# Will this change to a Trainium2 kernel pass its check?

The kernel runs 3 model parts in a row (beit, dsv2, gptneo) on the 8 cores of one Trainium2 chip. It is written with Tile and Bass and kept as a source tree under src/, which a build step joins into one file. The check builds it, runs it in the instruction-level simulator with the race detector on, and compares the outputs with a reference. The source before the change passes.

## The change

~~~diff
--- a/src/beit/finish.py
+++ b/src/beit/finish.py
@@ -15,5 +15,5 @@
     sb, (group, own) = env.sb, place(t)
     every = sb["dsv2.hT"][:, :, :, own] if group == 0 else sb["beit.y0_all"][:]
     to = env.outs[0][t * 128 : (t + 1) * 128, :]
-    return output.rows(env, every, sb[f"beit.y_flat{t % 2}"], sb[f"beit.y_rows{t % 2}"], to)
+    return output.rows(env, every, sb[f"beit.y_flat{t % 2}"], sb[f"beit.y_rows{t}"], to)
 
--- a/src/beit/plan.py
+++ b/src/beit/plan.py
@@ -29,12 +29,12 @@
     Buf("beit.w_down", (MT, D), BF, "start", "dsv2.hand"),
     *(Buf(f"beit.part{t}", (D,), BF, "beit.ffn", "dsv2.hand") for t in range(TT)),
     *(Buf(f"beit.yT{g}", (KT, (b - a) * SHARE), BF, "beit.ffn", "dsv2.experts") for g, (a, b) in enumerate(GROUPS)),
-    *(Buf(f"beit.y_flat{i}", (KT, 128), BF, "dsv2.experts", "neo.cache") for i in range(2)),
-    *(Buf(f"beit.y_rows{i}", (D,), BF, "dsv2.experts", "neo.cache") for i in range(2)),
+    *(Buf(f"beit.y_flat{i}", (KT, 128), BF, "dsv2.attention", "dsv2.norm") for i in range(2)),
+    *(Buf(f"beit.y_rows{t}", (D,), BF, "dsv2.attention", "dsv2.norm") for t in range(TT)),
     Buf("beit.mix_all", (TT, 128), BF, "beit.qkv", "dsv2.hand"),
     *(Buf(f"beit.h2T_all{t}", (8, KT, SHARE), BF, "beit.qkv", "dsv2.hand") for t in range(TT)),
     Buf("beit.parts", (TT, D), BF, "beit.qkv", "dsv2.hand"),
-    Buf("beit.y0_all", (8, KT, SHARE), BF, "dsv2.attention", "dsv2.experts"),
+    Buf("beit.y0_all", (8, KT, SHARE), BF, "dsv2.attention", "dsv2.norm"),
 ]
 LANDING_LATE = ("beit.y0_all",)
 LANDING = ("beit.mix_all", *(f"beit.h2T_all{t}" for t in range(TT)), "beit.parts")
--- a/src/common/output.py
+++ b/src/common/output.py
@@ -7,10 +7,12 @@
     nc.vector.tensor_copy(order[:, :, :half], every[:, :, :half])
     nc.scalar.copy(order[:, :, half:], every[:, :, half:])
     yield
-    for j in range(0, blocks, 8):
+    yield from turned(env, lambda j: flat[:, j, :], out, to)
+def turned(env, columns, out, to):
+    for j in range(0, out.shape[1] // 128, 8):
         ps = env.ps.take(TURN, (8, 128), BF)
         for i in range(8):
-            nc.tensor.transpose(ps[:, i, :], flat[:, j + i, :], env.k["eye"])
+            env.nc.tensor.transpose(ps[:, i, :], columns(j + i), env.k["eye"])
         env.evac.copy(out[:, j * 128 : (j + 8) * 128], ps[:].rearrange("p j f -> p (j f)"))
         yield
     env.store(to, out[:])
--- a/src/dsv2/finish.py
+++ b/src/dsv2/finish.py
@@ -4,11 +4,13 @@
 def run(env, a):
     nc, sb, y = env.nc, env.sb, env.sb[f"dsv2.yT{a}"]
     ps = reduce.columns(env, sb["dsv2.parts"][:, a], KT)
-    nc.vector.tensor_tensor(y[:], ps[:], sb["dsv2.x2T"][:, a], ALU.add)
-    env.ex.gather(sb[f"dsv2.y_all{a}"][:], y[:], "R p j t -> S p R j t")
+    nc.vector.tensor_tensor(y[:].rearrange("p t j -> p j t"), ps[:], sb["dsv2.x2T"][:, a], ALU.add)
+    env.ex.gather(everyone(env, a), y[:], "R p t j -> S p R t j")
     yield
+def everyone(env, a):
+    return env.sb[f"dsv2.h2T_all{a}"][:].rearrange("p r j t -> p r (j t)").rearrange("p r (t j) -> p r t j", j=KT)
 def rows(env, a):
-    sb = env.sb
     to = env.outs[1][a * 128 : (a + 1) * 128, :]
-    return output.rows(env, sb[f"dsv2.y_all{a}"][:], sb[f"dsv2.y_flat{a}"], sb[f"dsv2.y_rows{a % 2}"], to)
+    tokens = everyone(env, a).rearrange("p r t j -> p (r t) j")
+    return output.turned(env, lambda j: tokens[:, :, j], env.sb[f"dsv2.y_rows{a % 2}"], to)
 
--- a/src/dsv2/plan.py
+++ b/src/dsv2/plan.py
@@ -40,17 +40,15 @@
     *(Buf(f"dsv2.{n}{i}", (128,), BF, "dsv2.experts", "neo.attention") for n in ("silu", "lifted") for i in range(3)),
     *(Buf(f"dsv2.hid{a}", (MT, 128), BF, "dsv2.experts", "neo.last" if a == 1 else LAST[a]) for a in range(TT)),
     Buf("dsv2.w_down", (MT, D), BF, "dsv2.experts", "neo.attention"),
-    *(Buf(f"dsv2.yT{a}", (KT, SHARE), BF, "dsv2.experts", "end") for a in range(TT)),
-    *(Buf(f"dsv2.y_flat{a}", (KT, 128), BF, "neo.last", "end") for a in range(TT)),
+    *(Buf(f"dsv2.yT{a}", (SHARE, KT), BF, "dsv2.experts", "end") for a in range(TT)),
     *(Buf(f"dsv2.y_rows{i}", (D,), BF, "neo.last", "end") for i in range(2)),
-    Buf("dsv2.hT", (8, KH, OWN), BF, "beit.qkv", "dsv2.experts"),
+    Buf("dsv2.hT", (8, KH, OWN), BF, "beit.qkv", "dsv2.norm"),
     Buf("dsv2.latT", (8, BLOCKS, OWN), BF, "beit.qkv", "dsv2.attention"),
-    *(Buf(f"dsv2.y_all{a}", (8, KT, SHARE), BF, "dsv2.attention", "end") for a in range(TT)),
     Buf("dsv2.parts", (TT, D), BF, "dsv2.attention", "end"),
-    *(Buf(f"dsv2.h2T_all{a}", (8, KT, SHARE), BF, "dsv2.attention", LAST[a]) for a in range(TT)),
+    *(Buf(f"dsv2.h2T_all{a}", (8, KT, SHARE), BF, "dsv2.attention", "end") for a in range(TT)),
 ]
 HANDED = ("dsv2.hT", "dsv2.latT")
-LANDING = ("dsv2.parts", *(f"dsv2.y_all{a}" for a in range(TT)), *(f"dsv2.h2T_all{a}" for a in range(TT)))
+LANDING = ("dsv2.parts", *(f"dsv2.h2T_all{a}" for a in range(TT)))
 def loads(env):
     ins = env.ins
     whole = lambda tile: tile[:]
--- a/src/gptneo/norm.py
+++ b/src/gptneo/norm.py
@@ -1,7 +1,8 @@
 from src.common import norms
+from src.dsv2.finish import everyone
 from src.gptneo.config import B, EPS
 def rows_before(env):
-    return env.sb["dsv2.y_all2"][:, 7]
+    return everyone(env, 2)[:, 7].rearrange("p t j -> p j t")
 def run(env):
     env.vec.turn("neo")
     x = rows_before(env)
--- a/src/gptneo/plan.py
+++ b/src/gptneo/plan.py
@@ -7,9 +7,9 @@
     *vectors.bufs("neo", VECTORS, "neo.attention", "dsv2.attention"),
     Buf("neo.k_past", (B, HEADS, DH), BF, "dsv2.experts", "neo.attention"),
     Buf("neo.kT", (HEADS, B, PAST), BF, "neo.attention", "neo.attention"),
-    *(Buf(f"neo.w_{n}", (KT, HEADS * DH), BF, "neo.cache", "neo.attention") for n in "qkv"),
-    Buf("neo.v_past", (B, HEADS, DH), BF, "neo.last", "neo.attention"),
-    Buf("neo.w_o", (HEADS, D), BF, "neo.cache", "neo.attention"),
+    *(Buf(f"neo.w_{n}", (KT, HEADS * DH), BF, "dsv2.experts", "neo.attention") for n in "qkv"),
+    Buf("neo.v_past", (B, HEADS, DH), BF, "dsv2.experts", "neo.attention"),
+    Buf("neo.w_o", (HEADS, D), BF, "dsv2.experts", "neo.attention"),
     Buf("neo.b_o", (QUARTER,), BF, "dsv2.attention", "end"),
     Buf("neo.hT", (KT, B), BF, "neo.cache", "neo.attention"),
     Buf("neo.q", (PAIRS,), BF, "neo.attention", "neo.attention"),
@@ -34,9 +34,9 @@
     cache = lambda ap: ap.rearrange("b h r e -> r b h e")
     out = [load._replace(at="w4") for load in vectors.loads("neo", VECTORS, ins)]
     out += [Load("neo.k_past", whole, cache(ins["gptneo_k_past"][:, :, :, :]), at="w5")]
-    out += [Load(f"neo.w_{n}", whole, blocks(ins[f"gptneo_w_{n}"][:, :])) for n in "qkv"]
-    out.append(Load("neo.v_past", whole, cache(ins["gptneo_v_past"][:, :, :, :])))
-    out.append(Load("neo.w_o", whole, blocks(ins["gptneo_w_o"][:, :])))
+    out += [Load(f"neo.w_{n}", whole, blocks(ins[f"gptneo_w_{n}"][:, :]), at="w5") for n in "qkv"]
+    out.append(Load("neo.v_past", whole, cache(ins["gptneo_v_past"][:, :, :, :]), at="w5"))
+    out.append(Load("neo.w_o", whole, blocks(ins["gptneo_w_o"][:, :]), at="w5"))
     for c in range(4):
         quarter = ins["gptneo_b_o"][c * QUARTER : (c + 1) * QUARTER]
         out.append(Load("neo.b_o", lambda tile, c=c: tile[32 * c : 32 * c + B], quarter.partition_broadcast(B), at="w4"))
--- a/src/schedule.py
+++ b/src/schedule.py
@@ -70,63 +70,74 @@
     env.phase("dsv2.attention")
     landing = [env.sb[n] for n in (*beit_plan.LANDING_LATE, *dsv2_plan.LANDING, *neo_plan.LANDING)]
     with env.ex.open("dsv2", landing, 14):
-        norms_left = second_attention(env)
-        last_attention(env, *experts(env, norms_left))
+        last_attention(env, experts(env, second_attention(env)))
 def second_attention(env):
     stages = (dsv2_query.run, dsv2_lift.run, dsv2_attention.run, dsv2_project.run, dsv2_project.norm)
     Q, L, A, P, N = ([stage(env, a) for a in range(3)] for stage in stages)
+    first = [beit_finish.rows(env, t) for t in range(4)]
+    beit_finish.send_first(env)
+    steps(*first[1:])
     steps(*Q)
     steps(L[0], Q[0], A[0])
     env.stream.issue("w4", env.marks["dsv2.lift"])
-    steps(L[1], A[0], L[2], A[0], Q[2], P[0], A[2], Q[1], A[2], A[1], A[2])
+    steps(L[1], A[0], L[2], A[0], Q[2], P[0], A[2], Q[1], first[1], A[2], A[1], first[2], A[2])
     env.phase("dsv2.norm")
-    steps(N[0], A[1], N[0])
+    steps(first[0], N[0], A[1], N[0])
     env.tc.no_sync_barrier()
-    steps(P[2], A[1], P[1])
+    steps(P[2], first[3], A[1], first[0], P[1])
+    run_all(*first)
     return N
 def experts(env, N):
     stages = (dsv2_experts.up, dsv2_experts.down, dsv2_finish.run)
     U, D, F = ((lambda a, *columns, stage=stage: stage(env, a, *columns)) for stage in stages)
+    barrier = env.tc.no_sync_barrier
     env.phase("dsv2.experts")
     run_all(U(0, range(0, 2)))
     steps(N[2])
-    env.tc.no_sync_barrier()
+    barrier()
     run_all(U(0, range(2, 4)), N[2])
-    env.tc.no_sync_barrier()
+    barrier()
     env.stream.issue("w5", env.marks["dsv2.norm.last"])
-    run_all(U(0, range(4, 7)), N[1])
-    beit_finish.send_first(env)
-    first = [beit_finish.rows(env, t) for t in range(4)]
-    steps(first[1], first[2])
-    run_all(U(2), D(0))
+    run_all(U(0, range(4, 6)))
+    steps(N[1])
+    barrier()
+    run_all(U(0, range(6, 7)), N[1])
+    barrier()
+    run_all(U(2), D(2))
+    dsv2_experts.send(env, 2)
+    run_all(D(0))
     dsv2_experts.send(env, 0)
-    steps(first[1], first[2])
-    steps(first[1], first[2], first[3], first[0])
-    run_all(D(2))
-    dsv2_experts.send(env, 2)
-    run_all(first[3], first[0])
-    env.phase("neo.cache", env.marks["dsv2_up2"])
+    barrier()
+    env.phase("neo.cache")
+    run_all(F(2))
+    barrier()
+    run_all(U(1, range(0, 4)))
+    barrier()
+    norm = neo_norm.run(env)
     run_all(F(0))
-    env.tc.no_sync_barrier()
-    run_all(U(1), F(2))
-    norms.load_tables(env, env.marks["dsv2_up1"])
+    steps(norm, norm)
+    barrier()
+    run_all(U(1, range(4, 6)))
+    norms.load_tables(env, env.marks["dsv2_up1.last"])
+    steps(norm)
+    barrier()
+    run_all(U(1, range(6, 7)))
+    barrier()
+    norms.load_tables(env, env.marks["dsv2_up1.last"])
     env.phase("neo.last")
-    second = [dsv2_finish.rows(env, a) for a in range(3)]
-    steps(second[0])
-    run_all(D(1))
+    run_all(norm, D(1))
     dsv2_experts.send(env, 1)
-    return second, F(1)
-def last_attention(env, second, finish):
+    return F(1)
+def last_attention(env, finish):
+    rows = [dsv2_finish.rows(env, a) for a in range(3)]
     env.phase("neo.attention")
-    run_all(second[0])
-    weave(neo_norm.run(env), neo_cache.run(env))
+    run_all(neo_cache.run(env), neo_qkv.run(env))
     attention = neo_attention.run(env)
-    run_all(neo_qkv.run(env))
     steps(attention, attention)
     run_all(finish, attention, neo_project.run(env), neo_finish.base(env))
-    run_all(second[2])
+    run_all(rows[2], rows[0])
     env.tc.no_sync_barrier()
-    run_all(second[1], neo_finish.run(env))
+    run_all(rows[1], neo_finish.run(env))
 def run(env):
     with env.tc.manual_schedule(engines={ENG.PE, ENG.Pool}):
         first_half(env)
~~~

## Review

The diff splits output.rows in src/common/output.py into rows and a new generator turned, and writes env.nc for nc in the loop that moves. What do lines 1 to 25 of that file show about the names nc, half and blocks, and about the copies and the transposes?

~~~text
$ cat -n src/common/output.py | sed -n '1,25p'
1	from src.common.banks import TURN
2	from src.common.types import BF
3	def rows(env, every, flat, out, to):
4	    nc, blocks = env.nc, flat.shape[1]
5	    order = flat[:].rearrange("p j (r t) -> p r j t", r=8)
6	    half = blocks // 2
7	    nc.vector.tensor_copy(order[:, :, :half], every[:, :, :half])
8	    nc.scalar.copy(order[:, :, half:], every[:, :, half:])
9	    yield
10	    for j in range(0, blocks, 8):
11	        ps = env.ps.take(TURN, (8, 128), BF)
12	        for i in range(8):
13	            nc.tensor.transpose(ps[:, i, :], flat[:, j + i, :], env.k["eye"])
14	        env.evac.copy(out[:, j * 128 : (j + 8) * 128], ps[:].rearrange("p j f -> p (j f)"))
15	        yield
16	    env.store(to, out[:])
~~~

Lines 3 to 16 show one copy step, then one step per eight blocks on TURN, then a store; nc, blocks and half are locals of rows, and in the diff turned uses env.nc and the width of out instead. From the schedule hunk: where do steps and run_all in src/schedule.py come from, and what precedes second_attention?

~~~text
$ cat -n src/schedule.py | sed -n '1,80p'
1	from src.beit import attention as beit_attention
2	from src.beit import ffn as beit_ffn
3	from src.beit import finish as beit_finish
4	from src.beit import norm as beit_norm
5	from src.beit import plan as beit_plan
6	from src.beit import project as beit_project
7	from src.beit import qkv as beit_qkv
8	from src.beit.config import ORDER
9	from src.common import norms, warm
10	from src.common.order import pipeline, steps, weave
11	from src.common.order import run as run_all
12	from src.common.types import ENG
13	from src.dsv2 import attention as dsv2_attention
14	from src.dsv2 import experts as dsv2_experts
15	from src.dsv2 import finish as dsv2_finish
16	from src.dsv2 import fold as dsv2_fold
17	from src.dsv2 import hand as dsv2_hand
18	from src.dsv2 import lift as dsv2_lift
19	from src.dsv2 import plan as dsv2_plan
20	from src.dsv2 import project as dsv2_project
21	from src.dsv2 import query as dsv2_query
22	from src.gptneo import attention as neo_attention
23	from src.gptneo import cache as neo_cache
24	from src.gptneo import finish as neo_finish
25	from src.gptneo import norm as neo_norm
26	from src.gptneo import plan as neo_plan
27	from src.gptneo import project as neo_project
28	from src.gptneo import qkv as neo_qkv
29	PHASES = [
30	    "start", "beit.qkv", "beit.attention", "beit.ffn", "dsv2.hand", "dsv2.attention", "dsv2.norm",
31	    "dsv2.experts", "neo.cache", "neo.last", "neo.attention", "end",
32	]
33	def first_half(env):
34	    env.phase("start")
35	    norms.load_tables(env)
36	    warm.spin(env, 34)
37	    env.stream.issue("s1")
38	    env.load_own([*beit_plan.own_loads(env), *dsv2_plan.own_loads(env)])
39	    env.stream.issue("s2")
40	    env.stream.issue("small")
41	    env.phase("beit.qkv")
42	    with env.ex.open("beit", [env.sb[n] for n in (*beit_plan.LANDING, *dsv2_plan.HANDED)], 14):
43	        weave(beit_norm.run(env), beit_qkv.run(env))
44	        env.phase("beit.attention")
45	        env.stream.issue("s3")
46	        attention = [beit_attention.run(env, t) for t in ORDER]
47	        next(attention[0])
48	        beit_qkv.values(env)
49	        pipeline(attention)
50	        beit_norm.own(env)
51	        beit_project.fold_bias(env)
52	        warm.spin(env, 6)
53	        run_all(beit_project.run(env, 0), beit_project.run(env, 1))
54	        env.tc.no_sync_barrier()
55	        env.phase("beit.ffn")
56	        env.vec.turn("dsv2")
57	        dsv2_fold.tables(env)
58	        dsv2_fold.run(env)
59	        U = lambda t: beit_ffn.run(env, t)
60	        F = lambda t: beit_finish.run(env, t)
61	        warm.spin(env, 4)
62	        pipeline([U(1), U(2), U(3)])
63	        env.stream.issue("w2", env.marks["beit.up1"])
64	        env.phase("dsv2.hand")
65	        weave(F(1), U(0))
66	        norms.load_tables(env, env.marks["beit.up0.last"])
67	        run_all(F(2), F(3), dsv2_hand.run(env), F(0))
68	        warm.spin(env, 8)
69	def second_half(env):
70	    env.phase("dsv2.attention")
71	    landing = [env.sb[n] for n in (*beit_plan.LANDING_LATE, *dsv2_plan.LANDING, *neo_plan.LANDING)]
72	    with env.ex.open("dsv2", landing, 14):
73	        norms_left = second_attention(env)
74	        last_attention(env, *experts(env, norms_left))
75	def second_attention(env):
76	    stages = (dsv2_query.run, dsv2_lift.run, dsv2_attention.run, dsv2_project.run, dsv2_project.norm)
77	    Q, L, A, P, N = ([stage(env, a) for a in range(3)] for stage in stages)
78	    steps(*Q)
79	    steps(L[0], Q[0], A[0])
80	    env.stream.issue("w4", env.marks["dsv2.lift"])
~~~

From the diff, which sets h2T_all to live until end and receives y in it: who reads or writes h2T_all, y_all, yT, y_flat, y_rows, y0_all and hT over src, and where are marks used?

~~~text
$ grep -rnE 'h2T_all|y_all|yT|y_flat|y_rows|y0_all|dsv2\.hT|marks\[' src
src/gptneo/norm.py:4:    return env.sb["dsv2.y_all2"][:, 7]
src/schedule.py:63:        env.stream.issue("w2", env.marks["beit.up1"])
src/schedule.py:66:        norms.load_tables(env, env.marks["beit.up0.last"])
src/schedule.py:80:    env.stream.issue("w4", env.marks["dsv2.lift"])
src/schedule.py:96:    env.stream.issue("w5", env.marks["dsv2.norm.last"])
src/schedule.py:108:    env.phase("neo.cache", env.marks["dsv2_up2"])
src/schedule.py:112:    norms.load_tables(env, env.marks["dsv2_up1"])
src/common/env.py:9:        self.marks[f"{name}.last"] = inst
src/beit/project.py:38:        env.ex.gather(sb[f"beit.h2T_all{t}"][:], sb[f"beit.h2T{t}"][:], "R p j t -> S p R j t")
src/beit/plan.py:31:    *(Buf(f"beit.yT{g}", (KT, (b - a) * SHARE), BF, "beit.ffn", "dsv2.experts") for g, (a, b) in enumerate(GROUPS)),
src/beit/plan.py:32:    *(Buf(f"beit.y_flat{i}", (KT, 128), BF, "dsv2.experts", "neo.cache") for i in range(2)),
src/beit/plan.py:33:    *(Buf(f"beit.y_rows{i}", (D,), BF, "dsv2.experts", "neo.cache") for i in range(2)),
src/beit/plan.py:35:    *(Buf(f"beit.h2T_all{t}", (8, KT, SHARE), BF, "beit.qkv", "dsv2.hand") for t in range(TT)),
src/beit/plan.py:37:    Buf("beit.y0_all", (8, KT, SHARE), BF, "dsv2.attention", "dsv2.experts"),
src/beit/plan.py:39:LANDING_LATE = ("beit.y0_all",)
src/beit/plan.py:40:LANDING = ("beit.mix_all", *(f"beit.h2T_all{t}" for t in range(TT)), "beit.parts")
src/beit/finish.py:10:    nc.vector.tensor_tensor(sb[f"beit.yT{group}"][:, :, own], y[:], sb["beit.base_m"][:, :, t * SHARE : (t + 1) * SHARE], ALU.add)
src/beit/finish.py:13:    env.ex.gather(env.sb["beit.y0_all"][:], env.sb["beit.yT1"][:], "R p j t -> S p R j t")
src/beit/finish.py:16:    every = sb["dsv2.hT"][:, :, :, own] if group == 0 else sb["beit.y0_all"][:]
src/beit/finish.py:18:    return output.rows(env, every, sb[f"beit.y_flat{t % 2}"], sb[f"beit.y_rows{t % 2}"], to)
src/beit/ffn.py:12:    acts = sb[f"beit.h2T_all{t}"]
src/dsv2/experts.py:7:    sb, here, acts = env.sb, slice(a * 128, (a + 1) * 128), env.sb[f"dsv2.h2T_all{a}"]
src/dsv2/query.py:12:        accumulate(nc, ps[:, m, :], [(w[:, j, m * 128 : (m + 1) * 128], sb["dsv2.hT"][:, :, j, own]) for j in range(KH)])
src/dsv2/hand.py:10:    y, out = sb["beit.yT0"], sb["dsv2.latT_own"]
src/dsv2/hand.py:12:    env.ex.gather(sb["dsv2.hT"][:], y[:], "R p j t -> S p R j t")
src/dsv2/project.py:15:    y = sb["beit.yT0"][:, :, a * SHARE : (a + 1) * SHARE].unsqueeze(1).to_broadcast([128, 2, KH, SHARE])
src/dsv2/project.py:22:    env.ex.gather(sb[f"dsv2.h2T_all{a}"][:], sb["dsv2.h2T"][:, a], "R p j t -> S p R j t")
src/dsv2/plan.py:43:    *(Buf(f"dsv2.yT{a}", (KT, SHARE), BF, "dsv2.experts", "end") for a in range(TT)),
src/dsv2/plan.py:44:    *(Buf(f"dsv2.y_flat{a}", (KT, 128), BF, "neo.last", "end") for a in range(TT)),
src/dsv2/plan.py:45:    *(Buf(f"dsv2.y_rows{i}", (D,), BF, "neo.last", "end") for i in range(2)),
src/dsv2/plan.py:46:    Buf("dsv2.hT", (8, KH, OWN), BF, "beit.qkv", "dsv2.experts"),
src/dsv2/plan.py:48:    *(Buf(f"dsv2.y_all{a}", (8, KT, SHARE), BF, "dsv2.attention", "end") for a in range(TT)),
src/dsv2/plan.py:50:    *(Buf(f"dsv2.h2T_all{a}", (8, KT, SHARE), BF, "dsv2.attention", LAST[a]) for a in range(TT)),
src/dsv2/plan.py:52:HANDED = ("dsv2.hT", "dsv2.latT")
src/dsv2/plan.py:53:LANDING = ("dsv2.parts", *(f"dsv2.y_all{a}" for a in range(TT)), *(f"dsv2.h2T_all{a}" for a in range(TT)))
src/dsv2/finish.py:5:    nc, sb, y = env.nc, env.sb, env.sb[f"dsv2.yT{a}"]
src/dsv2/finish.py:8:    env.ex.gather(sb[f"dsv2.y_all{a}"][:], y[:], "R p j t -> S p R j t")
src/dsv2/finish.py:13:    return output.rows(env, sb[f"dsv2.y_all{a}"][:], sb[f"dsv2.y_flat{a}"], sb[f"dsv2.y_rows{a % 2}"], to)
~~~

Hazards so far: y_flat1 shared by rows 1 and 3 while steps(*first[1:]) begins both; y arriving in h2T_all while it is read; memory for the earlier neo weights; TURN banks; barrier order and w5 loads. From the imports at schedule lines 10 and 11, what does each call of steps and run advance?

~~~text
$ grep -rnE '.*' src/common/order.py
1:from concourse import mybir
2:SYNC, LATER = (
3:    mybir.DependencyInfo(c, mybir.DependencyReason.DATA) for c in (mybir.DependencyClass.Sync, mybir.DependencyClass.NoSync)
4:)
5:def after(tc, late, early, info=SYNC):
6:    tc.add_manual_dep(late, getattr(early.ins, "name", None) or early.name, info)
7:def run(*threads):
8:    for thread in threads:
9:        for _ in thread:
10:            pass
11:def steps(*threads):
12:    for thread in threads:
13:        next(thread, None)
14:def pipeline(threads, lag=1):
15:    active, threads, step = [], list(threads), 0
16:    while active or threads:
17:        if threads and step % lag == 0:
18:            active.insert(0, threads.pop(0))
19:        active = [t for t in active if next(t, active) is not active]
20:        step += 1
21:def weave(*threads):
22:    active = list(threads)
23:    while active:
24:        active = [t for t in active if next(t, active) is not active]
25:def chain(*threads):
26:    for thread in threads:
27:        yield from thread
~~~

From diff hunk src/beit/finish.py: which y_flat, source and group does rows(env, t) take, and is rows a plain function whose arguments are fixed at once?

~~~text
$ cat -n src/beit/finish.py | sed -n '1,20p'
1	from src.beit.config import KT, place
2	from src.common import output, reduce
3	from src.common.types import ALU, F32, SHARE
4	def run(env, t):
5	    nc, sb = env.nc, env.sb
6	    ps = reduce.columns(env, sb["beit.parts"][:, t], KT)
7	    y = env.small.tile([128, KT, SHARE], F32, name="y")
8	    env.mark(f"beit.finish{t}", nc.vector.tensor_tensor(y[:], ps[:], env.vec.spread("beit.ls_m", SHARE), ALU.mult))
9	    group, own = place(t)
10	    nc.vector.tensor_tensor(sb[f"beit.yT{group}"][:, :, own], y[:], sb["beit.base_m"][:, :, t * SHARE : (t + 1) * SHARE], ALU.add)
11	    yield
12	def send_first(env):
13	    env.ex.gather(env.sb["beit.y0_all"][:], env.sb["beit.yT1"][:], "R p j t -> S p R j t")
14	def rows(env, t):
15	    sb, (group, own) = env.sb, place(t)
16	    every = sb["dsv2.hT"][:, :, :, own] if group == 0 else sb["beit.y0_all"][:]
17	    to = env.outs[0][t * 128 : (t + 1) * 128, :]
18	    return output.rows(env, every, sb[f"beit.y_flat{t % 2}"], sb[f"beit.y_rows{t % 2}"], to)
~~~

From grep line src/common/env.py:9: how do marks, phase and store work?

~~~text
$ grep -rnE '.*' src/common/env.py
1:import concourse.bass as bass
2:class Env:
3:    def __init__(self, tc, ins, outs):
4:        self.tc, self.nc, self.ins, self.outs = tc, tc.nc, ins, outs
5:        self.sb = self.ps = self.ex = self.k = self.vec = self.small = self.work = self.evac = self.pipes = self.stream = None
6:        self.marks = {}
7:    def mark(self, name, inst):
8:        self.marks.setdefault(name, inst)
9:        self.marks[f"{name}.last"] = inst
10:    def phase(self, name, gate=None):
11:        self.sb.now = self.sb.at[name]
12:        self.stream.issue(name, gate)
13:    def store(self, to, src):
14:        self.nc.sync.dma_start(to, src, cond=self.core == 0)
15:    def load_own(self, items):
16:        self.core = core = self.nc.sync.partition_id()
17:        for buf, blocks, ap in items:
18:            rows = self.sb[buf].shape[0] // blocks
19:            for a in range(blocks):
20:                self.nc.sync.dma_start(self.sb[buf][a * rows : (a + 1) * rows], ap[bass.ds(core, 1), a].squeeze(0))
~~~

From diff hunk src/beit/plan.py: where do KT, TT, GROUPS and D there come from, which decide the count of transposing steps and the places of the rows?

~~~text
$ cat -n src/beit/plan.py | sed -n '1,42p'
1	from src.beit.config import D, DH, FF, GROUPS, HEADS, KT, MT, OWN, SPAN, T, TT, VECTORS
2	from src.common import vectors
3	from src.common.arena import Buf
4	from src.common.stream import Load
5	from src.common.types import BF, F32, SHARE
6	BUFS = [
7	    *vectors.bufs("beit", VECTORS, "dsv2.hand"),
8	    *(Buf(f"beit.in{t}", (D,), BF, "start", "beit.qkv") for t in range(TT)),
9	    *(Buf(f"beit.xn{t}", (D,), BF, "beit.qkv", "beit.qkv") for t in range(TT)),
10	    Buf("beit.hT", (KT, T), BF, "beit.qkv", "beit.qkv"),
11	    *(Buf(f"beit.w_{n}", (KT, 128), BF, "start", "beit.qkv") for n in "qkv"),
12	    Buf("beit.x_own", (D,), BF, "start", "beit.attention", OWN),
13	    Buf("beit.base_a", (KT, OWN), F32, "beit.attention", "dsv2.hand"),
14	    *(Buf(f"beit.qT{h}", (T,), BF, "beit.qkv", "beit.attention") for h in range(HEADS)),
15	    Buf("beit.kT", (T,), BF, "beit.qkv", "beit.attention"),
16	    Buf("beit.vT", (T,), BF, "beit.qkv", "beit.attention"),
17	    Buf("beit.v", (TT, HEADS * DH), BF, "beit.qkv", "beit.attention"),
18	    Buf("beit.bias", (HEADS, SPAN), BF, "start", "beit.attention"),
19	    *(Buf(f"beit.p{i}", (T,), BF, "beit.attention", "beit.attention") for i in range(4)),
20	    *(Buf(f"beit.pT{i}", (HEADS, TT, 128), BF, "beit.attention", "beit.attention") for i in range(2)),
21	    Buf("beit.mix", (TT, 128), BF, "beit.attention", "beit.attention"),
22	    Buf("beit.w_o", (8, D), BF, "start", "dsv2.hand"),
23	    Buf("beit.x2T", (KT, OWN), F32, "beit.attention", "dsv2.hand"),
24	    Buf("beit.base_m", (KT, OWN), F32, "beit.attention", "dsv2.hand"),
25	    *(Buf(f"beit.h2T{t}", (KT, SHARE), BF, "beit.attention", "dsv2.hand") for t in range(TT)),
26	    Buf("beit.b_up", (MT,), F32, "beit.attention", "dsv2.hand"),
27	    Buf("beit.w_up", (KT, FF), BF, "start", "dsv2.hand"),
28	    *(Buf(f"beit.hid{i}", (MT, 128), BF, "beit.ffn", "dsv2.hand") for i in range(2)),
29	    Buf("beit.w_down", (MT, D), BF, "start", "dsv2.hand"),
30	    *(Buf(f"beit.part{t}", (D,), BF, "beit.ffn", "dsv2.hand") for t in range(TT)),
31	    *(Buf(f"beit.yT{g}", (KT, (b - a) * SHARE), BF, "beit.ffn", "dsv2.experts") for g, (a, b) in enumerate(GROUPS)),
32	    *(Buf(f"beit.y_flat{i}", (KT, 128), BF, "dsv2.experts", "neo.cache") for i in range(2)),
33	    *(Buf(f"beit.y_rows{i}", (D,), BF, "dsv2.experts", "neo.cache") for i in range(2)),
34	    Buf("beit.mix_all", (TT, 128), BF, "beit.qkv", "dsv2.hand"),
35	    *(Buf(f"beit.h2T_all{t}", (8, KT, SHARE), BF, "beit.qkv", "dsv2.hand") for t in range(TT)),
36	    Buf("beit.parts", (TT, D), BF, "beit.qkv", "dsv2.hand"),
37	    Buf("beit.y0_all", (8, KT, SHARE), BF, "dsv2.attention", "dsv2.experts"),
38	]
39	LANDING_LATE = ("beit.y0_all",)
40	LANDING = ("beit.mix_all", *(f"beit.h2T_all{t}" for t in range(TT)), "beit.parts")
41	def loads(env):
42	    ins = env.ins
~~~

A steps call advances a thread once for each time it is listed, and rows fixes its tiles when called, so rows 1 and 3 both copy into y_flat1 first. From import line 3 of beit/plan.py: does src/common/arena.py give one tile per name, and how does it place lifetimes in memory?

~~~text
$ cat -n src/common/arena.py | sed -n '1,80p'
1	from random import Random
2	from typing import NamedTuple
3	from src.common.types import F32, P
4	ALIGN = 64
5	class Buf(NamedTuple):
6	    name: str
7	    shape: tuple
8	    dtype: object
9	    first: str
10	    last: str
11	    rows: int = P
12	    @property
13	    def bytes(self):
14	        n = 4 if self.dtype == F32 else 2
15	        for s in self.shape:
16	            n *= s
17	        return -(-n // ALIGN) * ALIGN
18	def fit(order, spans):
19	    offsets, done = {}, []
20	    for b in order:
21	        lo, hi = spans[b.name]
22	        taken = sorted((offsets[o.name], offsets[o.name] + o.bytes) for o in done if spans[o.name][0] <= hi and lo <= spans[o.name][1])
23	        spot = 0
24	        for start, end in taken:
25	            if spot + b.bytes <= start:
26	                break
27	            spot = max(spot, end)
28	        offsets[b.name] = spot
29	        done.append(b)
30	    return offsets, max(offsets[b.name] + b.bytes for b in order)
31	def place(bufs, stages, tries=60):
32	    at = {name: i for i, name in enumerate(stages)}
33	    spans = {b.name: (at[b.first], at[b.last]) for b in bufs}
34	    assert len(spans) == len(bufs), "two buffers of one name"
35	    assert all(lo <= hi for lo, hi in spans.values()), "a span that ends before it begins"
36	    life = {b.name: spans[b.name][1] - spans[b.name][0] + 1 for b in bufs}
37	    draw, best = Random(1), None
38	    for n in range(tries):
39	        blur = 0 if n < 2 else 1.5
40	        weight = {b.name: b.bytes * (life[b.name] if n else 1) * 2 ** draw.uniform(-blur, blur) for b in bufs}
41	        found = fit(sorted(bufs, key=lambda b: (-weight[b.name], b.name)), spans)
42	        if best is None or found[1] < best[1]:
43	            best = found
44	    return best
45	class Arena:
46	    def __init__(self, pool, bufs, stages):
47	        self.pool, self.bufs, self.made = pool, {b.name: b for b in bufs}, {}
48	        self.offsets, self.used = place(bufs, stages)
49	        self.at, self.now = {name: i for i, name in enumerate(stages)}, 0
50	    def __getitem__(self, name):
51	        b = self.bufs[name]
52	        assert self.at[b.first] <= self.now <= self.at[b.last], f"{name} used outside {b.first}..{b.last}"
53	        if name not in self.made:
54	            label = name.replace(".", "_")
55	            self.made[name] = self.pool.tile([b.rows, *b.shape], b.dtype, name=label, tag=label, offset=self.offsets[name])
56	        return self.made[name]
~~~

How are D, KT, KH, GROUPS and SHARE set, what does place return, and which banks does TURN take?

~~~text
$ grep -rnE '\b(D|KT|KH|GROUPS|SHARE|OWN|TT|LAST|TURN|MT|QUARTER|HEADS|DH|B|PAST|T|FF)\b.* = |def place|return .*(own|slice\(|GROUPS)|\bTURN\b' src
src/gptneo/config.py:2:B, D, HEADS, DH, PAST = 16, 2048, 2, 128, 128
src/gptneo/config.py:3:KT, QUARTER = D // 128, D // 4
src/gptneo/finish.py:1:from src.common.banks import TURN, WIDE
src/gptneo/finish.py:8:    turned = env.ps.take(TURN, (QUARTER,), BF)
src/gptneo/cache.py:2:from src.common.banks import TURN
src/gptneo/cache.py:8:            ps = env.ps.take(TURN, (8, PAST), BF)
src/schedule.py:89:    U, D, F = ((lambda a, *columns, stage=stage: stage(env, a, *columns)) for stage in stages)
src/common/turn.py:1:from src.common.banks import TURN
src/common/turn.py:3:    ps = env.ps.take(TURN, (count, 128))
src/common/output.py:1:from src.common.banks import TURN
src/common/output.py:11:        ps = env.ps.take(TURN, (8, 128), BF)
src/common/arena.py:31:def place(bufs, stages, tries=60):
src/common/banks.py:4:TURN = (3, 4)
src/common/vectors.py:2:from src.common.banks import TURN
src/common/vectors.py:28:        ps = env.ps.take(TURN, (n,), BF)
src/common/types.py:11:SHARE = P // CORES
src/beit/norm.py:3:from src.common.banks import TURN
src/beit/norm.py:13:        ps = env.ps.take(TURN, (T,), BF)
src/beit/norm.py:20:    ps = env.ps.take(TURN, (KT, OWN), BF)
src/beit/config.py:2:T, D, FF = 512, 1024, 4096 // 8
src/beit/config.py:3:HEADS, DH = 2, 64
src/beit/config.py:4:KT, TT, MT = D // 128, T // 128, FF // 128
src/beit/config.py:5:OWN = 64
src/beit/config.py:10:GROUPS = ((1, 4), (0, 1))
src/beit/config.py:11:def place(t):
src/beit/config.py:14:    return g, slice(at, at + SHARE)
src/beit/project.py:3:from src.common.banks import SMALL, TURN
src/beit/project.py:20:    turned = env.ps.take(TURN, (blocks, 8, SHARE), BF)
src/beit/plan.py:53:    return [("beit.x_own", TT, own)]
src/beit/qkv.py:2:from src.common.banks import TURN, WIDE
src/beit/qkv.py:21:    ps = env.ps.take(TURN, (TT, 128), BF)
src/dsv2/query.py:1:from src.common.banks import SMALL, TURN
src/dsv2/query.py:10:    ps = env.ps.take(TURN if a < 2 else SMALL, (HEADS + 1, 128))
src/dsv2/config.py:2:T, D, HALF = 384, 2048, 1024
src/dsv2/config.py:3:HEADS, NOPE, ROPE, DV, LORA = 2, 128, 64, 128, 512
src/dsv2/config.py:7:TT, KH, KT, KL, MT = T // 128, HALF // 128, D // 128, LORA // 128, 7
src/dsv2/config.py:8:OWN = 48
src/dsv2/hand.py:2:from src.common.banks import SMALL, TURN
src/dsv2/hand.py:19:    ps = env.ps.take(TURN, (KL + 1, OWN))
src/dsv2/plan.py:7:LAST = ("dsv2.experts", "neo.cache", "dsv2.experts")
(45 lines in all)
~~~

From the diff's env.ex.gather into h2T_all, whose ex is opened at schedule line 72: what does the exchange wait on, and which counts does it use?

~~~text
$ grep -rnE '.*' src/common/exchange.py
1:from src.common.types import ALL
2:class Exchange:
3:    def __init__(self, tc):
4:        self.tc, self.handle, self.next = tc, None, 0
5:    def open(self, name, landing, count):
6:        return Opened(self, name, [t[:] for t in landing], count)
7:    def _send(self, dst, src, hold=False, **pattern):
8:        sem = self.handle.sems[self.next]
9:        self.next += 1
10:        with self.tc.high_priority():
11:            inc = self.handle.remote_dma_broadcast_einops(dst, src, remote_sem=sem, **pattern)
12:        return self.handle.wait_inc(sem, inc, acquire=[dst], block_collective=hold)
13:    def gather(self, dst, src, pattern, hold=False):
14:        return self._send(dst, src, hold, repeat=pattern)
15:    def swap(self, dst, src, pattern):
16:        return self._send(dst, src, rearrange=pattern)
17:class Opened:
18:    def __init__(self, exchange, name, landing, count):
19:        self.exchange = exchange
20:        self.context = exchange.tc.collective(replica_groups=ALL, shared_outs=landing, sems=count, stream=name)
21:    def __enter__(self):
22:        self.exchange.handle, self.exchange.next = self.context.__enter__(), 0
23:    def __exit__(self, *error):
24:        self.exchange.handle = None
25:        return self.context.__exit__(*error)
~~~

The arena makes one tile per name, D 1024 gives eight blocks, so transposes of row 1 come in its second step, after row 3's copy. Still open is y arriving in h2T_all while it is read. From grep line src/dsv2/experts.py:7: what reads acts, and what follows before send?

~~~text
$ grep -rnE '.*' src/dsv2/experts.py
1:from src.common import pipes
2:from src.common.banks import HIGH
3:from src.common.types import ACT
4:from src.dsv2.config import EXPERT, HID, KT, MT
5:SIZES = [min(128, HID - m * 128) for m in range(MT)]
6:def up(env, a, columns=range(MT)):
7:    sb, here, acts = env.sb, slice(a * 128, (a + 1) * 128), env.sb[f"dsv2.h2T_all{a}"]
8:    block = lambda w: lambda m: [(w[:, j, m * 128 : m * 128 + SIZES[m]], acts[:, :, j, :]) for j in range(KT)]
9:    def factors(m):
10:        if m * 128 >= EXPERT:
11:            return None
12:        return sb["dsv2.gate" if m * 128 + SIZES[m] <= EXPERT else "dsv2.gate_mixed"]
13:    weight = lambda m: factors(m) and factors(m)[:, here]
14:    scratch = [(sb[f"dsv2.silu{i}"], sb[f"dsv2.lifted{i}"]) for i in range(3)]
15:    weigh = {f.tensor.name: f for f in map(factors, columns) if f}.values()
16:    hid, gate, lift = sb[f"dsv2.hid{a}"], sb["dsv2.w_gate"], sb["dsv2.w_up"]
17:    sizes = {m: SIZES[m] for m in columns}
18:    pipes.gated(
19:        env, f"dsv2_up{a}", hid, sizes, block(gate), block(lift), ACT.Silu, weight, scratch, (acts, gate, lift), weigh
20:    )
21:    yield
22:def down(env, a):
23:    sb, part, hid, w = env.sb, env.sb[f"dsv2.part{a}"], env.sb[f"dsv2.hid{a}"], env.sb["dsv2.w_down"]
24:    pipes.rows(env, f"dsv2_down{a}", part, lambda cols: [(hid[:n, m, :], w[:n, m, cols]) for m, n in enumerate(SIZES)], (hid, w), ring=HIGH)
25:    yield
26:def send(env, a):
27:    sb, part = env.sb, env.sb[f"dsv2.part{a}"]
28:    env.ex.swap(sb["dsv2.parts"][:, a], part[:], "R (S t) n -> S (R t) n")
~~~

From the gptneo/plan.py and schedule hunks, which run norm in neo.cache and hoist weights to dsv2.experts: what spans have the tiles that the phase check in arena.py line 52 covers, and which land late?

~~~text
$ cat -n src/gptneo/plan.py | sed -n '1,50p'
1	from src.common import vectors
2	from src.common.arena import Buf
3	from src.common.stream import Load
4	from src.common.types import BF, F32
5	from src.gptneo.config import B, D, DH, HEADS, KT, PAIRS, PAST, QUARTER, VECTORS
6	BUFS = [
7	    *vectors.bufs("neo", VECTORS, "neo.attention", "dsv2.attention"),
8	    Buf("neo.k_past", (B, HEADS, DH), BF, "dsv2.experts", "neo.attention"),
9	    Buf("neo.kT", (HEADS, B, PAST), BF, "neo.attention", "neo.attention"),
10	    *(Buf(f"neo.w_{n}", (KT, HEADS * DH), BF, "neo.cache", "neo.attention") for n in "qkv"),
11	    Buf("neo.v_past", (B, HEADS, DH), BF, "neo.last", "neo.attention"),
12	    Buf("neo.w_o", (HEADS, D), BF, "neo.cache", "neo.attention"),
13	    Buf("neo.b_o", (QUARTER,), BF, "dsv2.attention", "end"),
14	    Buf("neo.hT", (KT, B), BF, "neo.cache", "neo.attention"),
15	    Buf("neo.q", (PAIRS,), BF, "neo.attention", "neo.attention"),
16	    Buf("neo.kv", (2, PAIRS), F32, "neo.attention", "neo.attention"),
17	    Buf("neo.qk", (PAIRS,), F32, "neo.attention", "neo.attention"),
18	    Buf("neo.s", (PAIRS,), F32, "neo.attention", "neo.attention"),
19	    Buf("neo.p", (PAST + 1,), F32, "neo.attention", "neo.attention", PAIRS),
20	    Buf("neo.p_new", (PAIRS,), BF, "neo.attention", "neo.attention", PAIRS),
21	    Buf("neo.pT", (PAIRS,), BF, "neo.attention", "neo.attention"),
22	    Buf("neo.new", (PAIRS,), F32, "neo.attention", "neo.attention"),
23	    Buf("neo.mixT", (PAIRS,), BF, "neo.attention", "neo.attention"),
24	    Buf("neo.part", (D,), BF, "neo.attention", "end", B),
25	    Buf("neo.base", (QUARTER,), F32, "neo.attention", "end"),
26	    Buf("neo.y", (QUARTER,), BF, "neo.attention", "end"),
27	    Buf("neo.parts", (D,), BF, "dsv2.attention", "end"),
28	]
29	LANDING = ("neo.parts",)
30	def loads(env):
31	    ins = env.ins
32	    whole = lambda tile: tile[:]
33	    blocks = lambda ap: ap.rearrange("(j p) n -> p j n", p=128)
34	    cache = lambda ap: ap.rearrange("b h r e -> r b h e")
35	    out = [load._replace(at="w4") for load in vectors.loads("neo", VECTORS, ins)]
36	    out += [Load("neo.k_past", whole, cache(ins["gptneo_k_past"][:, :, :, :]), at="w5")]
37	    out += [Load(f"neo.w_{n}", whole, blocks(ins[f"gptneo_w_{n}"][:, :])) for n in "qkv"]
38	    out.append(Load("neo.v_past", whole, cache(ins["gptneo_v_past"][:, :, :, :])))
39	    out.append(Load("neo.w_o", whole, blocks(ins["gptneo_w_o"][:, :])))
40	    for c in range(4):
41	        quarter = ins["gptneo_b_o"][c * QUARTER : (c + 1) * QUARTER]
42	        out.append(Load("neo.b_o", lambda tile, c=c: tile[32 * c : 32 * c + B], quarter.partition_broadcast(B), at="w4"))
43	    return out
~~~

The gptneo lines show neo.hT from neo.cache; the experts lines show up reading acts before down and send. The peers' side of that order, total memory and stream gates were not read and stay open. Does the check find the y_flat1 overwrite as wrong values?

## Verdict

1. The change starts the beit output rows in dsv2.attention, gives them four y_rows tiles, keeps two y_flat tiles, hoists the neo loads, and lands dsv2 y in h2T_all.
2. y_flat: src/beit/finish.py line 18 picks y_flat{t % 2}, so rows 1 and 3 share y_flat1. arena.py lines 53 to 56 make one tile per name.
3. output.py lines 7 to 9 copy into flat in the first step; lines 10 to 15 transpose it in the next (beit D 1024 gives eight blocks). order.py line 13 advances a thread once for each time it is listed.
4. Before, the first steps were for 1 and 2; 3 and 0 began in the call in which 1 and 2 had already finished ahead of them. Now steps(*first[1:]) runs the copies of 1, 2 and 3, and first[1] transposes only later. Row 3's copy has replaced row 1's data, with no unordered access: Tile likely orders the two writes and the read in program order. Output rows 128 to 255 then hold tile 3's tokens.
5. Row 0 shares y_flat0 with row 2, but first[2] takes its transposing step before first[0] starts. That pair is safe.
6. h2T_all: experts.py lines 7 to 20 read it in up, before down and send; a peer's y likely needs those parts. The exchange's enforcement was not read, so this is open but light.
7. Memory total, stream gates and barriers stay open; none was shown to fail. The overwrite in step 4 is certain in the source and weighs most.

Forecast: wrong values.

## The check

~~~text
tile_stack_beit_dsv2_gptneo.py: 46 modules, 1418 lines
Relative error of output 0 in the simulator: 6.739e-01
Relative error of output 1 in the simulator: 5.898e-03
Relative error of output 2 in the simulator: 6.364e-03
E   AssertionError: relative error 6.739382e-01 > 2e-2 in output 0
E   assert 0.6739382101411326 < 0.02
1 failed
~~~

## Finding the cause

The check failed with error 6.739e-01 in output 0 only, as forecast, while outputs 1 and 2 passed. Which lines of the changed src/schedule.py create and advance the four beit row threads, and in which order?

~~~text
$ grep -rnE 'first|phase\(|barrier\(' src/schedule.py
33:def first_half(env):
34:    env.phase("start")
41:    env.phase("beit.qkv")
44:        env.phase("beit.attention")
54:        env.tc.no_sync_barrier()
55:        env.phase("beit.ffn")
64:        env.phase("dsv2.hand")
70:    env.phase("dsv2.attention")
77:    first = [beit_finish.rows(env, t) for t in range(4)]
78:    beit_finish.send_first(env)
79:    steps(*first[1:])
83:    steps(L[1], A[0], L[2], A[0], Q[2], P[0], A[2], Q[1], first[1], A[2], A[1], first[2], A[2])
84:    env.phase("dsv2.norm")
85:    steps(first[0], N[0], A[1], N[0])
86:    env.tc.no_sync_barrier()
87:    steps(P[2], first[3], A[1], first[0], P[1])
88:    run_all(*first)
94:    env.phase("dsv2.experts")
97:    barrier()
99:    barrier()
103:    barrier()
105:    barrier()
110:    barrier()
111:    env.phase("neo.cache")
113:    barrier()
115:    barrier()
119:    barrier()
123:    barrier()
125:    barrier()
127:    env.phase("neo.last")
133:    env.phase("neo.attention")
139:    env.tc.no_sync_barrier()
143:        first_half(env)
~~~

Lines 79 to 88 show that row 3's copy comes at line 79 and row 1's transposes only at line 83, while row 3's transposes come at line 87. Does starting row 3 at line 85, beside row 0, cure output 0 and keep the transposes in place?

The check names output 0, relative error 6.739e-01 against 2e-2; outputs 1 and 2 are within the bound. Line 79 of src/schedule.py, set off by the change, is steps(*first[1:]): it runs the first step of rows 1, 2 and 3. That step is the copy into flat in src/common/output.py. Line 18 of src/beit/finish.py gives rows 1 and 3 the same y_flat1, and the arena makes one tile per name. Row 3's copy therefore replaces row 1's block before first[1] transposes it at line 83, and token rows 128 to 255 are stored with tile 3's values. The race detector has nothing to report. Rows 0 and 2 share y_flat0, but row 2 is transposed at line 83 before row 0 is copied at line 85.

~~~diff
--- a/src/schedule.py
+++ b/src/schedule.py
@@ -76,13 +76,13 @@
     Q, L, A, P, N = ([stage(env, a) for a in range(3)] for stage in stages)
     first = [beit_finish.rows(env, t) for t in range(4)]
     beit_finish.send_first(env)
-    steps(*first[1:])
+    steps(*first[1:3])
     steps(*Q)
     steps(L[0], Q[0], A[0])
     env.stream.issue("w4", env.marks["dsv2.lift"])
     steps(L[1], A[0], L[2], A[0], Q[2], P[0], A[2], Q[1], first[1], A[2], A[1], first[2], A[2])
     env.phase("dsv2.norm")
-    steps(first[0], N[0], A[1], N[0])
+    steps(first[0], first[3], N[0], A[1], N[0])
     env.tc.no_sync_barrier()
     steps(P[2], first[3], A[1], first[0], P[1])
     run_all(*first)
~~~

Output 0 should come within 2e-2, because row 1 is transposed at line 83 before row 3 is copied at line 85, and row 3's transposes stay at line 87. Outputs 1 and 2 should keep their errors near 6e-03, and the check likely passes with no race reported.

~~~text
tile_stack_beit_dsv2_gptneo.py: 46 modules, 1418 lines
Relative error of output 0 in the simulator: 3.436e-03
Relative error of output 1 in the simulator: 5.898e-03
Relative error of output 2 in the simulator: 6.364e-03
1 passed
~~~

The fix was run again with one part left out at a time (lines of the changed kernel):
- src/schedule.py:79: needed; without it: E   AssertionError: relative error 6.739382e-01 > 2e-2 in output 0
- src/schedule.py:85: not needed, the check passes without it.

What is left of the fix, which passes:

~~~diff
--- a/src/schedule.py
+++ b/src/schedule.py
@@ -76,7 +76,7 @@
     Q, L, A, P, N = ([stage(env, a) for a in range(3)] for stage in stages)
     first = [beit_finish.rows(env, t) for t in range(4)]
     beit_finish.send_first(env)
-    steps(*first[1:])
+    steps(*first[1:3])
     steps(*Q)
     steps(L[0], Q[0], A[0])
     env.stream.issue("w4", env.marks["dsv2.lift"])
~~~

## Why

In src/schedule.py, line 79 of the changed kernel, steps(*first[1:]), takes the first step of beit rows 1, 2 and 3. In src/common/output.py that step copies a token block into flat, and the next one transposes it. src/beit/finish.py picks y_flat{t % 2}, so rows 1 and 3 share beit.y_flat1, and row 3's copy replaced row 1's block before row 1 was transposed at line 83. The check gave relative error 6.739e-01 in output 0. With first[1:3] at line 79 and nothing else altered, it passed; with the line 85 edit alone, the same error returned.

To carry away: in these runs output 0 held where row 1 was transposed out of beit.y_flat1 before row 3 was copied in, and failed where row 3's copy came first.

Read before the verdict: src/common/output.py:1-25, src/schedule.py:1-80, src/beit/finish.py:1-20, src/beit/plan.py:1-42, src/common/arena.py:1-80, src/gptneo/plan.py:1-50.
